# Will this change to a Trainium2 kernel pass its check?

The kernel runs 3 model parts in a row (aimv2, helium, llama1b) on the 8 cores of one Trainium2 chip. It is written with Tile and Bass and kept as a source tree under src/, which a build step joins into one file. The check builds it, runs it in the instruction-level simulator with the race detector on, and compares the outputs with a reference. The source before the change passes.

## The change

~~~diff
--- a/src/common/arena.py
+++ b/src/common/arena.py
@@ -14,18 +14,19 @@
 TWIN2, TWIN2_END = WEIGHTS2 + 8 * K, WEIGHTS2 + 16 * K
 WORK2, WORK2_END = 112 * K, 132 * K
 CONSTS, CONSTS_END = 132 * K, 136 * K
-RECEIVE, RECEIVE_END = 136 * K, 206 * K
-assert RECEIVE_END <= SLAB
+RECEIVE, RECEIVE_END = 136 * K, 199 * K
+GAINS, GAINS_END = 199 * K, 206 * K
+assert GAINS_END <= SLAB
 AIMV2 = SimpleNamespace(
     rows=(0, 1, 2, 3), q=4, k=5, v=6, table=7,
     scores=(0, 1, 2, 3), weights=(4, 7), mix=(5, 6), project=(7, 1, 2, 3),
-    gate=(4, 4, 6, 4), up=(7, 5, 7, 5), hidden=(0, 1), third=(6, 4, 6, 4), down=((4, 5), (2, 3), (2, 3), (2, 3)),
+    gate=(4, 4, 6, 4), up=(5, 5, 7, 5), hidden=(0, 1), third=(3, 4, 6, 4), down=((6, 7), (2, 3), (2, 3), (2, 3)),
     fold=(2, 6, 2, 2), out=(2, 3, 3, 3),
 )
 HELIUM = SimpleNamespace(
-    norm=(1, 0), raw=((6, 7), (6, 7), (4, 5)), swapped=(4, 5, 7), scores=((6, 7), (6, 7), (4, 5)), weights=(0, 1), project=(2, 5, 7),
+    norm=(1, 0), raw=((6, 7), (6, 7), (4, 5)), swapped=(4, 5, 7), scores=((6, 7), (6, 7), (4, 5)), weights=(0, 1), project=(2, 7, 7),
 )
-LLAMA1B = SimpleNamespace(chain=3, qkv=2, past=2, values=2, keys=(6, 2, 6, 2))
+LLAMA1B = SimpleNamespace(chain=3, qkv=2, past=2, values=2, keys=(2, 6, 2, 6))
 class Arena:
     def __init__(self, nc, stack):
         self.nc = nc
--- a/src/common/gains.py
+++ b/src/common/gains.py
@@ -11,9 +11,9 @@
     def __init__(self, arena_, at, end):
         self.raw = {}
         self.raw["entry"], self.end = self.place(arena_, "entry", at, end)
-        at = arena.HIDDEN1
+        at = arena.GAINS
         for name in ("first", "second", "third"):
-            self.raw[name], at = self.place(arena_, name, at, arena.HIDDEN1_END)
+            self.raw[name], at = self.place(arena_, name, at, arena.GAINS_END)
     def place(self, arena_, name, at, end):
         _, rows, step = RAW[name]
         return arena_.place(f"gain_{name}", [rows, step * P], BF16, at, end)
--- a/src/schedule.py
+++ b/src/schedule.py
@@ -75,15 +75,15 @@
         (divide, a, 0), gain(dve, a.wg, range(8)), gain(act, a.wu, range(4)), (warm, 4, 3),
         (project, a, 1), (send_x1, a, 1), (weights, a, 0), (copy, a, 0, act), (mix, a, 0), (warm, 7, 1),
         (project, a, 2), (send_x1, a, 2), (project, a, 3), (send_x1, a, 3), (send_mix, a, 0),
-        (h_loads.load_front, b, [a.x1R[1]]), (h_loads.load_rest, b, [a.x1R[1]]), gain(act, a.wu, range(4, 8)), (gains.turn, 4, 2), (warm, 7, 1),
+        (h_loads.load_front, b, [a.mixR[3]]), (h_loads.load_rest, b, [a.mixR[3]]), gain(act, a.wu, range(4, 8)), (warm, 7, 4),
         (sq, a, 1, dve), (up, a, 1, 0, range(4)), (sums, a, 1), (roots, a, 1), (up, a, 1, 0, range(4, 8)), (halve, a, 1), (activate, a, 1), (up, a, 1, 1),
-        (multiply, a, 1), (warm, 7, 1), (turn, a, 1), (down, a, 1, dve, act), (send_down, a, 1),
+        (multiply, a, 1), (warm, 7, 1), (turn, a, 1), (down, a, 1, dve, act), (send_down, a, 1), (gains.turn, 6, 2),
         (sq, a, 2, dve), (up, a, 2, 0), (h_weights.twice, b), (sums, a, 2), (roots, a, 2), scale(dve, 0, 0, range(4)), (halve, a, 2), (activate, a, 2),
         (up, a, 2, 1), (sq, a, 3, act), scale(dve, 0, 0, range(4, 8)), (multiply, a, 2), (h_weights.angles, b, (4, 5)), (warm, 2, 3), (turn, a, 2),
         scale(act, 1, 0, range(4)), (warm, 2, 4),
         (a_fold.run, a, 1), (a_fold.send, a, 1), scale(dve, 0, 1, range(8)), (project, a, 0), scale(act, 1, 0, range(4, 8)), (down, a, 2, act, act),
         (send_down, a, 2), (h_weights.add_up, b, 0), (up, a, 3, 0), (sums, a, 3), (roots, a, 3), scale(dve, 1, 1, range(8)),
-        (h_weights.add_up, b, 1), (halve, a, 3), (activate, a, 3), (up, a, 3, 1), (send_x1, a, 0), (multiply, a, 3), (warm, 7, 1),
+        (h_weights.add_up, b, 1), (halve, a, 3), (activate, a, 3), (up, a, 3, 1), (send_x1, a, 0), (multiply, a, 3),
     ]
 def helium(k, a, b, c):
     act, dve = k.act, k.dve
@@ -108,16 +108,15 @@
         (scores, b, 1, 0), (scores, b, 1, 1), (warm, 2, 3),
         (exponents, b, 1, 0), (exponents, b, 1, 1),
         (l_loads.load_cache, c, "k", [0, 1], [c.xR, a.ys[3]]), (l_loads.load_cache, c, "v", [0, 1], [c.xR]), (l_loads.load_back, c, [c.xR]), (l_enter.turn, c), (l_enter.gain, c),
-        (l_qkv.products, c, 0), (l_enter.sums, c), (divide, b, 1, 0), (divide, b, 1, 1), (l_enter.roots, c), (l_qkv.scale_tables, c), (l_qkv.products, c, 1),
-        (l_qkv.rotate, c), (weights, b, 1, 0, act), (weights, b, 1, 1, act),
-        (sq, a, b, 2, dve), (products, a, b, 2, 0), (rounded, b, 2, 0), *mix(1, 0), *mix(1, 1), keys[0], (products, a, b, 2, 1), (sums, b, 2), (roots, b, 2),
-        (swap, b, 2, 0), (rotate, b, 2, 0), (l_scores.spread, c), (products, a, b, 2, 2), (rounded, b, 2, 1), keys[1], (swap, b, 2, 1), (values, b, 2), (spread, b, 2), (table, b, 2),
-        (rotate, b, 2, 1), keys[2], keys[3], (scores, b, 2, 0), (scores, b, 2, 1), (l_scores.scores, c), (exponents, b, 2, 0), (exponents, b, 2, 1), (l_scores.exponents, c), (up, a, 0, 1), (warm, 6, 2),
+        (up, a, 0, 1, range(3)), (l_qkv.products, c, 0), (l_enter.sums, c), (divide, b, 1, 0), (divide, b, 1, 1), (l_enter.roots, c), (l_qkv.products, c, 1), (up, a, 0, 1, range(3, 8)), (a_up.multiply, a, 0),
+        (l_qkv.scale_tables, c), (l_qkv.rotate, c), (weights, b, 1, 0, act), (weights, b, 1, 1, act), (turn, a, 0),
+        (sq, a, b, 2, dve), (products, a, b, 2, 0), (rounded, b, 2, 0), *mix(1, 0), *mix(1, 1), (l_scores.spread, c), (down, a, 0, act, act), (send_down, a, 0), keys[0], (products, a, b, 2, 1), (sums, b, 2), (roots, b, 2),
+        (swap, b, 2, 0), (rotate, b, 2, 0), (products, a, b, 2, 2), (rounded, b, 2, 1), keys[1], (swap, b, 2, 1), (values, b, 2), (spread, b, 2), (table, b, 2),
+        (rotate, b, 2, 1), keys[2], keys[3], (scores, b, 2, 0), (scores, b, 2, 1), (l_scores.scores, c), (exponents, b, 2, 0), (exponents, b, 2, 1), (l_scores.exponents, c), (h_project.run, a, b, 1),
         (divide, b, 2, 0), (divide, b, 2, 1), (weights, b, 2, 0, act), (weights, b, 2, 1, dve), *mix(2, 0), *mix(2, 1),
-        (a_up.multiply, a, 0), (l_scores.divide, c), (turn, a, 0), (l_mix.turn, c), (down, a, 0, act, act), (send_down, a, 0), (l_mix.values, c), (l_mix.lift, c), (l_mix.send, c), (a_fold.all_rows, a, 1, dve, 3),
-        (outputs.send_y1, b, 0), (outputs.store_y0, a, 1), (outputs.store_y1, 0),
-        (h_project.run, a, b, 1), (outputs.send_y1, b, 1), (h_project.run_first, a, b, 2), (h_project.run_heads, b, 2, (0, 1)), (outputs.send_y1, b, 2),
-        (fold, a, 0), (l_project.run, b, c), (outputs.send_y2, c), (a_fold.rows, a, 0), (outputs.send_y0, a), (a_fold.all_rows, a, 2, dve, 1), (a_fold.all_rows, a, 3, act, 0),
+        (l_scores.divide, c), (l_mix.turn, c), (l_mix.values, c), (l_mix.lift, c), (l_mix.send, c), (outputs.send_y1, b, 0), (outputs.send_y1, b, 1), (a_fold.all_rows, a, 1, dve, 3),
+        (outputs.store_y0, a, 1), (outputs.store_y1, 0),
+        (h_project.run, a, b, 2), (outputs.send_y1, b, 2), (fold, a, 0), (l_project.run, b, c), (outputs.send_y2, c), (a_fold.rows, a, 0), (outputs.send_y0, a), (a_fold.all_rows, a, 2, dve, 1), (a_fold.all_rows, a, 3, act, 0),
         (outputs.close,), (outputs.store_last, a, b, c),
     ]
 
~~~

## Review

The change moves the gain tiles from HIDDEN1 to a new GAINS region cut from RECEIVE, changes PSUM bank tables and reorders steps. Which byte ranges does src/common/arena.py give, and how does place check them?

~~~text
$ cat -n src/common/arena.py | sed -n '1,80p'
1	from types import SimpleNamespace
2	from src.common.types import BF16, F32, P
3	SLAB = 207 * 1024
4	BANKS = 8
5	K = 1024
6	ENTRY, ENTRY_KEYS, ENTRY_END = 0, 16 * K, 24 * K
7	WEIGHTS1, WEIGHTS1_END = 24 * K, 49 * K
8	WORK1, WORK1_END = 49 * K, 88 * K
9	SOFTMAX1 = WORK1
10	HEADS1 = WORK1 + 8 * K
11	HIDDEN1, HIDDEN1_END = WORK1 + 12 * K, WORK1 + 12 * K + 7040
12	DOWN1 = WORK1_END - 11 * K
13	WEIGHTS2, WEIGHTS2_END = 88 * K, 112 * K
14	TWIN2, TWIN2_END = WEIGHTS2 + 8 * K, WEIGHTS2 + 16 * K
15	WORK2, WORK2_END = 112 * K, 132 * K
16	CONSTS, CONSTS_END = 132 * K, 136 * K
17	RECEIVE, RECEIVE_END = 136 * K, 206 * K
18	assert RECEIVE_END <= SLAB
19	AIMV2 = SimpleNamespace(
20	    rows=(0, 1, 2, 3), q=4, k=5, v=6, table=7,
21	    scores=(0, 1, 2, 3), weights=(4, 7), mix=(5, 6), project=(7, 1, 2, 3),
22	    gate=(4, 4, 6, 4), up=(7, 5, 7, 5), hidden=(0, 1), third=(6, 4, 6, 4), down=((4, 5), (2, 3), (2, 3), (2, 3)),
23	    fold=(2, 6, 2, 2), out=(2, 3, 3, 3),
24	)
25	HELIUM = SimpleNamespace(
26	    norm=(1, 0), raw=((6, 7), (6, 7), (4, 5)), swapped=(4, 5, 7), scores=((6, 7), (6, 7), (4, 5)), weights=(0, 1), project=(2, 5, 7),
27	)
28	LLAMA1B = SimpleNamespace(chain=3, qkv=2, past=2, values=2, keys=(6, 2, 6, 2))
29	class Arena:
30	    def __init__(self, nc, stack):
31	        self.nc = nc
32	        self.slab = stack.enter_context(nc.sbuf_tensor("slab", [P, SLAB // 2], BF16))
33	        self.base = nc.sbuf_base - SLAB
34	        self.bank = [stack.enter_context(nc.psum_tensor(f"bank{i}", [P, 512], F32)) for i in range(BANKS)]
35	        self.used = {}
36	    def place(self, name, shape, dtype, at, end=SLAB):
37	        size = 2 if dtype == BF16 else 4
38	        for n in shape[1:]:
39	            size *= n
40	        assert at % 64 == 0 and at + size <= end, (name, at, size, end)
41	        tensor = self.nc.alloc_sbuf_tensor_at(name, list(shape), dtype, offset=self.base + at)
42	        self.used[name] = (at, at + size)
43	        return tensor, -(-(at + size) // 64) * 64
44	    def lay(self, places, at, end, prefix=""):
45	        out = {}
46	        for name, (shape, dtype) in places.items():
47	            out[name], at = self.place(prefix + name, shape, dtype, at, end)
48	        return out, at
49	def wide(bank):
50	    return bank.bitcast(BF16)
~~~

arena.py gives RECEIVE 136K to 206K before the change; the new end is 199K and gains get 199K to 206K, 7168 bytes; place asserts at line 40 that an item fits its end. How does src/common/gains.py place, load and turn the gains?

~~~text
$ cat -n src/common/gains.py | sed -n '1,80p'
1	from src.common import arena
2	from src.common.types import BF16, P
3	RAW = {
4	    "entry": ("aimv2_g_a", 2, 4),
5	    "first": ("aimv2_g_m", 8, 1),
6	    "second": ("helium_g_a", 2, 8),
7	    "third": ("llama1b_g_a", 1, 16),
8	}
9	GROUPS = (("entry", "first"), ("second", "third"))
10	class Gains:
11	    def __init__(self, arena_, at, end):
12	        self.raw = {}
13	        self.raw["entry"], self.end = self.place(arena_, "entry", at, end)
14	        at = arena.HIDDEN1
15	        for name in ("first", "second", "third"):
16	            self.raw[name], at = self.place(arena_, name, at, arena.HIDDEN1_END)
17	    def place(self, arena_, name, at, end):
18	        _, rows, step = RAW[name]
19	        return arena_.place(f"gain_{name}", [rows, step * P], BF16, at, end)
20	def load(k, name):
21	    source, rows, _ = RAW[name]
22	    raw = k.gains.raw[name]
23	    return (raw, raw[:], k.ins[source][:].rearrange("(a f) -> a f", a=rows))
24	def turn(k, number, which):
25	    nc, bank, columns, ident = k.nc, k.bank[number], getattr(k.consts, f"gains{which}"), k.consts.ident
26	    k.take(k.pe, number)
27	    at, total = 0, columns.shape[1]
28	    for name in GROUPS[which - 1]:
29	        _, rows, step = RAW[name]
30	        raw = k.gains.raw[name]
31	        steps = raw[:].rearrange("a (p b) -> a b p", b=step)
32	        for b in range(step):
33	            one = dict(start=at == 0, stop=at + rows == total)
34	            inst = nc.tensor.matmul(bank[:, at : at + rows], steps[:, b, :], ident[0:rows, 0:rows], **one)
35	            at += rows
36	    mark = k.pe.add(inst)
37	    k.pe.over(*(k.gains.raw[name] for name in GROUPS[which - 1]))
38	    k.dve.wait(mark)
39	    k.give(k.dve.add(nc.vector.tensor_copy(columns[:], bank[:, 0:total])), number, f"gains{which}")
40	    k.dve.over(bank)
~~~

The three gain tiles take 256, 2048 and 4096 bytes, from 199K. Which step order do the first 80 lines of src/schedule.py give before the change?

~~~text
$ cat -n src/schedule.py | sed -n '1,80p'
1	from contextlib import ExitStack
2	from src import outputs
3	from src.aimv2 import attention as a_att
4	from src.aimv2 import fold as a_fold
5	from src.aimv2 import loads as a_loads
6	from src.aimv2 import mlp_down as a_down
7	from src.aimv2 import mlp_up as a_up
8	from src.aimv2 import norm as a_norm
9	from src.aimv2 import plan as a_plan
10	from src.aimv2 import project as a_project
11	from src.aimv2 import qkv as a_qkv
12	from src.common import arena, consts, exchange, gains
13	from src.common.core import Core
14	from src.common.play import CUT, play
15	from src.common.warm import warm
16	from src.helium import attention as h_att
17	from src.helium import loads as h_loads
18	from src.helium import norm as h_norm
19	from src.helium import plan as h_plan
20	from src.helium import project as h_project
21	from src.helium import qkv as h_qkv
22	from src.helium import weights as h_weights
23	from src.llama1b import cache as l_cache
24	from src.llama1b import enter as l_enter
25	from src.llama1b import loads as l_loads
26	from src.llama1b import mix as l_mix
27	from src.llama1b import plan as l_plan
28	from src.llama1b import project as l_project
29	from src.llama1b import qkv as l_qkv
30	from src.llama1b import scores as l_scores
31	def run(tc, ins, outs):
32	    with ExitStack() as stack:
33	        k = Core(tc, ins, outs, stack)
34	        a = a_plan.Plan(k.arena)
35	        b = h_plan.Plan(k.arena, a.receive_end)
36	        c = l_plan.Plan(k.arena, b.work_end, b.receive_end)
37	        k.gains = gains.Gains(k.arena, k.consts.end, arena.CONSTS_END)
38	        k.gathered = outputs.Gathered(k.nc, outs)
39	        buffers = [x[:] for x in a.received + b.received + c.received] + [x[:, :] for x in k.gathered.received]
40	        with exchange.opened(tc, buffers, 32) as k.exchange, tc.manual_schedule():
41	            play(k, "enter", enter(k, a, b, c))
42	            play(k, "aimv2", aimv2(k, a, b, c))
43	            play(k, "helium", helium(k, a, b, c))
44	def enter(k, a, b, c):
45	    dve = k.dve
46	    turn, copy, squares = a_norm.turn, a_norm.copy, a_norm.squares
47	    return [
48	        (a_loads.load_entry, a),
49	        (consts.first,), (warm, 7, 3), CUT,
50	        (consts.rest,), (h_weights.constants, b), CUT,
51	        (a_loads.load_mlp, a), (a_loads.load_own, a), (h_project.load_own, b), (l_loads.load_angles, c),
52	        (warm, 7, 4), (turn, a, 0), (copy, a, 0, dve), (squares, a, 0), (warm, 6, 2), (turn, a, 1), (copy, a, 1, dve), (squares, a, 1), (warm, 6, 2),
53	        (turn, a, 2), (copy, a, 2, dve), (squares, a, 2), (warm, 6, 2), (turn, a, 3), (copy, a, 3, dve), (squares, a, 3), CUT,
54	        (gains.turn, 7, 1), (warm, 6, 5), CUT,
55	        (a_norm.roots, a),
56	    ]
57	def aimv2(k, a, b, c):
58	    act, dve = k.act, k.dve
59	    scores, exponents, copy, mix, send_mix = a_att.scores, a_att.exponents, a_att.copy, a_att.mix, a_att.send
60	    divide, weights = a_att.divide, a_att.weights
61	    project, send_x1 = a_project.run, a_project.send
62	    gain = lambda lane, w, tiles: (a_up.gains, a, lane, w, tiles)
63	    scale = lambda lane, half, part, tiles: (h_weights.scale, b, lane, half, part, tiles)
64	    sq, up, sums, roots = a_up.squares, a_up.products, a_up.sums, a_up.roots
65	    halve, activate, multiply, turn, down, send_down = a_up.halve, a_up.activate, a_up.multiply, a_up.turn, a_down.run, a_down.send
66	    queries, keys, values = a_qkv.copy_queries, a_qkv.copy_keys, a_qkv.copy_values
67	    return [
68	        (a_qkv.gains_qk, a), (a_qkv.gains_v, a), (a_norm.diagonals, a), (a_qkv.products_qk, a),
69	        (a_qkv.products_v, a, range(6)), (queries, a, 1, 1), (keys, a), (queries, a, 2, 2),
70	        (scores, a, 1), (a_qkv.products_v, a, (6, 7)), (scores, a, 2), (scores, a, 3), (exponents, a, 1), (values, a),
71	        (queries, a, 0, 1), (scores, a, 0), (exponents, a, 2),
72	        (warm, 4, 2), (divide, a, 1), (weights, a, 1), (exponents, a, 3), (warm, 5, 2), (copy, a, 1, dve), (mix, a, 1), (send_mix, a, 1),
73	        (divide, a, 2), (weights, a, 2), (warm, 6, 1), (copy, a, 2, act), (exponents, a, 0), (mix, a, 2), (send_mix, a, 2),
74	        (divide, a, 3), (weights, a, 3), (warm, 5, 2), (copy, a, 3, dve), (mix, a, 3), (send_mix, a, 3),
75	        (divide, a, 0), gain(dve, a.wg, range(8)), gain(act, a.wu, range(4)), (warm, 4, 3),
76	        (project, a, 1), (send_x1, a, 1), (weights, a, 0), (copy, a, 0, act), (mix, a, 0), (warm, 7, 1),
77	        (project, a, 2), (send_x1, a, 2), (project, a, 3), (send_x1, a, 3), (send_mix, a, 0),
78	        (h_loads.load_front, b, [a.x1R[1]]), (h_loads.load_rest, b, [a.x1R[1]]), gain(act, a.wu, range(4, 8)), (gains.turn, 4, 2), (warm, 7, 1),
79	        (sq, a, 1, dve), (up, a, 1, 0, range(4)), (sums, a, 1), (roots, a, 1), (up, a, 1, 0, range(4, 8)), (halve, a, 1), (activate, a, 1), (up, a, 1, 1),
80	        (multiply, a, 1), (warm, 7, 1), (turn, a, 1), (down, a, 1, dve, act), (send_down, a, 1),
~~~

Hazards so far: shared bytes at 199K, late gains.turn, and banks. Where does the aimv2 plan put its tiles?

~~~text
$ cat -n src/aimv2/plan.py | sed -n '1,80p'
1	from src.aimv2.config import HIDDEN, KT, PARTS, STEP, TILES, TOKENS
2	from src.common import arena
3	from src.common.places import Places, per
4	from src.common.types import BF16, CORES, F32, P
5	ENTRY = {
6	    **per(TILES, "x", [P, KT * P], BF16),
7	    **per(2, "junk", [P, KT * P], BF16),
8	    "diag": ([P, 2, TILES, P], BF16),
9	    "table": ([P, TOKENS], F32),
10	}
11	TURNED = {"hT": ([P, KT, TOKENS], BF16)}
12	SQUARE = ([P, KT, P], BF16)
13	SQUARE0 = {"sq0": SQUARE}
14	SQUARES = {f"sq{t}": SQUARE for t in range(1, TILES)}
15	WEIGHTS = {
16	    **per(PARTS, "w1", [P, 2, STEP, P], BF16),
17	    "w1v": ([P, KT, P], BF16),
18	    "wo": ([P, KT, P], BF16),
19	    "wg": ([P, KT, HIDDEN], BF16),
20	    "wu": ([P, KT, HIDDEN], BF16),
21	    "wd": ([P, 3, KT * P], BF16),
22	}
23	SOFTMAX = {**per(TILES, "P", [P, TOKENS], BF16), **per(TILES, "PT", [P, TILES, P], BF16)}
24	HEADS = {
25	    "qT": ([P, TOKENS], BF16),
26	    "kT": ([P, TOKENS], BF16),
27	    "v": ([P, TILES, P], BF16),
28	}
29	ROWS = {
30	    **per(2, "tanh", [P, HIDDEN], F32),
31	    **per(2, "gate", [P, HIDDEN], F32),
32	    **per(2, "hid", [P, HIDDEN], BF16),
33	}
34	WORK = {
35	    "xs": ([P, TILES, P], BF16),
36	    **per(TILES, "mixs", [P, P], BF16),
37	    **per(TILES, "x1f", [P, P], F32),
38	    **per(TILES, "x1s", [P, P], BF16),
39	    **per(TILES, "ys", [P, P], BF16),
40	    "yn": ([P, P], BF16),
41	    "ssq": ([P, TILES], F32),
42	    "r": ([P, TILES], F32),
43	    "high": ([P, TILES], BF16),
44	    "low": ([P, TILES], F32),
45	    **per(TILES, "nmax", [P, 1], F32),
46	    **per(TILES, "rsum", [P, 1], F32),
47	    **per(TILES, "rinv", [P, 1], F32),
48	    **per(TILES, "mean", [P, 1], F32),
49	    **per(TILES, "rh", [P, 1], F32),
50	    **per(TILES, "c", [P, 1], F32),
51	}
52	DOWN = {**per(TILES, "dns", [P, KT, P], BF16), **per(TILES, "hidT", [P, 3, P], BF16)}
53	RECEIVE = {
54	    **per(TILES, "mixR", [P, CORES, P], BF16),
55	    **per(TILES, "x1R", [P, CORES, P], BF16),
56	    **per(TILES, "dnR", [P, CORES, P], BF16),
57	    **per(TILES - 1, "zR", [P, CORES, P], BF16),
58	}
59	ROWS_OUT = per(TILES - 1, "yN", [P, CORES, P], BF16)
60	class Plan(Places):
61	    def __init__(self, arena_):
62	        super().__init__(arena_, "a_")
63	        self.at = {}
64	        self.lay(ENTRY, arena.ENTRY, arena.ENTRY_KEYS)
65	        self.lay(TURNED, arena.ENTRY_KEYS, arena.ENTRY_END)
66	        self.lay(SQUARE0, arena.RECEIVE + (TILES + 1) * KT * P * 2, arena.RECEIVE_END)
67	        self.lay(SQUARES, arena.ENTRY_KEYS, arena.ENTRY_END)
68	        self.lay(WEIGHTS, arena.WEIGHTS1, arena.WEIGHTS1_END)
69	        self.lay(SOFTMAX, arena.SOFTMAX1, arena.HEADS1)
70	        self.lay(HEADS, arena.HEADS1, arena.HIDDEN1)
71	        self.lay(ROWS, arena.HIDDEN1, arena.HIDDEN1_END)
72	        self.lay(WORK, arena.HIDDEN1_END, arena.DOWN1)
73	        self.lay(DOWN, arena.DOWN1, arena.WORK1_END)
74	        self.receive_end = self.receive(RECEIVE, arena.RECEIVE, arena.RECEIVE_END)
75	        self.receive_end = self.lay(ROWS_OUT, self.receive_end, arena.RECEIVE_END)
~~~

The aimv2 plan lays received tiles from 136K upward and returns receive_end; sq0 sits inside that span. Where does src/helium/plan.py put its received tiles, and what does it hand on as receive_end?

~~~text
$ cat -n src/helium/plan.py | sed -n '1,70p'
1	from src.common import arena
2	from src.common.places import Places, per
3	from src.common.types import BF16, CORES, F32, P
4	from src.helium.config import HEADS, KT, OUT, OUT_KT, PAIR, TILES
5	WEIGHTS = {
6	    "wq": ([P, KT // PAIR, PAIR * HEADS * P], BF16),
7	    "wkv": ([P, KT // PAIR, PAIR * 2 * P], BF16),
8	    "tq": ([P, KT // PAIR, PAIR * HEADS * P], BF16),
9	    "tkv": ([P, KT // PAIR, PAIR * 2 * P], BF16),
10	    "wo": ([P, OUT_KT, OUT], BF16),
11	}
12	WORK = {
13	    "cosn": ([P, TILES, 64], BF16),
14	    "sinn": ([P, TILES, 64], BF16),
15	    "twice": ([P, 2, TILES, 64, 2], BF16),
16	    "angles": ([P, 2, TILES * P], BF16),
17	    "onesf": ([P, P], F32),
18	    "qkT": ([P, HEADS + 1, TILES * P], BF16),
19	    "v": ([P, TILES, P], BF16),
20	    "own": ([P, OUT // KT], BF16),
21	    **per(TILES, "diag", [P, P], F32),
22	    **per(2, "qkb", [P, 3 * P], BF16),
23	    **per(TILES, "mixsa", [P, P], BF16),
24	    **per(TILES, "mixsb", [P, P], BF16),
25	    **per(TILES, "ys", [P, OUT], BF16),
26	    **per(TILES, "mean", [P, 1], F32),
27	    **per(TILES, "r", [P, 1], F32),
28	    **per(TILES, "rq", [P, 1], F32),
29	    **per(TILES * HEADS, "shift", [P, 1], F32),
30	    **per(TILES * HEADS, "nmax", [P, 1], F32),
31	    **per(TILES * HEADS, "rsum", [P, 1], F32),
32	    **per(TILES * HEADS, "rinv", [P, 1], F32),
33	}
34	SOFTMAX = {**per(3, "P", [P, TILES * P], BF16), **per(3, "PT", [P, TILES, P], BF16)}
35	FOURTH = {"P3": ([P, TILES * P], BF16), "PT3": ([P, TILES, P], BF16)}
36	SQUARES = per(2, "sq", [P, KT, P], BF16)
37	ROTARY = {"turnA": ([P, 3, P], F32), "turnB": ([P, 3, P], F32)}
38	KEYS = {"turnK": ([P, P], F32)}
39	RECEIVE = {
40	    **per(TILES, "mixa", [P, CORES, P], BF16),
41	    **per(TILES, "mixb", [P, CORES, P], BF16),
42	}
43	class Plan(Places):
44	    def __init__(self, arena_, receive_at):
45	        super().__init__(arena_, "h_")
46	        self.at = {}
47	        self.lay(WEIGHTS, arena.WEIGHTS2, arena.WEIGHTS2_END)
48	        self.work_end = self.lay({**WORK, **KEYS}, arena.WORK2, arena.WORK2_END)
49	        self.lay(ROTARY, self.lay(SOFTMAX, arena.SOFTMAX1, arena.HEADS1), arena.HEADS1)
50	        self.lay(FOURTH, arena.WEIGHTS1 + 6 * arena.K, arena.WEIGHTS1 + 8 * arena.K)
51	        self.lay(SQUARES, arena.HEADS1, arena.HIDDEN1)
52	        self.receive_end = self.receive(RECEIVE, receive_at, arena.RECEIVE_END)
~~~

The helium plan follows the aimv2 end. Where does src/llama1b/plan.py place its tiles?

~~~text
$ cat -n src/llama1b/plan.py | sed -n '1,70p'
1	from src.common import arena
2	from src.common.places import Places, per
3	from src.common.types import BF16, CORES, F32, P
4	from src.llama1b.config import GROUP, HEAD, HEADS, KT, OUT, PAIRS, PAST, QUARTERS, ROWS, SEQS, TILES
5	CACHE = {
6	    **per(2, "kc", [P, SEQS // 2, TILES, HEAD], BF16),
7	    "keysT": ([P, PAIRS, PAST], BF16),
8	    "vc": ([P, SEQS, TILES, HEAD], BF16),
9	}
10	FRONT_A = {"wq": ([P, KT, HEADS * HEAD], BF16)}
11	FRONT_B = {"wkv": ([P, 2, KT, HEAD], BF16)}
12	BACK = {"wo": ([P, KT, OUT], BF16)}
13	EARLY = {
14	    "angles": ([1, 2, 32], BF16),
15	    "ownT": ([SEQS, QUARTERS, P], BF16),
16	    "mixq": ([P, QUARTERS, HEAD], BF16),
17	    "trigr": ([P, 2, 2, 32], F32),
18	}
19	TURN_A = {"turnA": ([P, HEADS + 1, HEAD], F32), "vnew": ([SEQS, HEAD], BF16)}
20	TURN_B = {"turnB": ([P, HEADS + 1, HEAD], F32), "knew": ([P, SEQS], BF16)}
21	TURNED = {"turned": ([P, HEADS + 1, HEAD], BF16)}
22	SPREAD = {
23	    "spread": ([P, PAIRS * GROUP], BF16),
24	    "trig": ([P, 2, 2, 32], F32),
25	    "vparts": ([P, HEAD], BF16),
26	}
27	TAIL = {
28	    "sq": ([P, KT, SEQS], BF16),
29	    "xg": ([P, KT, GROUP], BF16),
30	    "weights": ([P, PAST + SEQS], BF16),
31	    "weightsT": ([P, TILES, ROWS], BF16),
32	    "mixs": ([P, 2, SEQS], BF16),
33	    "ys": ([SEQS, OUT], BF16),
34	    "mean": ([P, 1], F32),
35	    "r": ([P, 1], F32),
36	    "nmax": ([P, 3], F32),
37	    "rsum": ([P, 3], F32),
38	    "rinv": ([P, 1], F32),
39	}
40	ENTER = {"xR": ([SEQS, CORES, OUT], BF16)}
41	RECEIVE = {"mixR": ([P, CORES, 2, SEQS], BF16)}
42	class Plan(Places):
43	    def __init__(self, arena_, work_at, receive_at):
44	        super().__init__(arena_, "l_")
45	        self.at = {}
46	        self.lay(CACHE, arena.ENTRY, arena.ENTRY_END)
47	        self.lay(FRONT_A, arena.TWIN2, arena.TWIN2_END)
48	        self.lay(SPREAD, self.lay(FRONT_B, arena.WEIGHTS1, arena.WEIGHTS1 + 4 * arena.K), arena.WEIGHTS1 + 6 * arena.K)
49	        self.lay(BACK, arena.RECEIVE, arena.RECEIVE + 8 * arena.K)
50	        self.lay(EARLY, work_at, arena.WORK2_END)
51	        rows = arena.HIDDEN1
52	        self.lay(TURN_A, rows, rows + 1408)
53	        self.lay(TURN_B, rows + 2 * 1408, rows + 3 * 1408)
54	        self.lay(TURNED, rows + 4 * 1408, rows + 4 * 1408 + 704)
55	        self.receive(ENTER, arena.RECEIVE + 12 * arena.K, arena.RECEIVE_END)
56	        enter = self.received
57	        self.lay(TAIL, self.receive(RECEIVE, receive_at, arena.RECEIVE_END), arena.SLAB)
58	        self.received += enter
~~~

The aimv2 tiles end at 172K (136K + 15 x 2K + 3 x 2K), helium's six of 2K (3 tiles, as its bank tables show) end at 184K, and llama1b mixR and TAIL start there; the limit SLAB allows TAIL above 199K. What numbers does src/llama1b/config.py give, so that the TAIL end is known?

~~~text
$ cat -n src/llama1b/config.py | sed -n '1,30p'
1	SEQS, WIDTH, HEAD, HEADS, PAST = 16, 2048, 64, 4, 512
2	KT = 16
3	TILES = PAST // 128
4	PAIRS = SEQS // 2
5	QUARTERS = 4
6	COLUMNS = (HEADS + 2) * HEAD
7	ROWS = SEQS * HEADS
8	GROUPS, GROUP = 4, 32
9	OUT = 256
10	EPS = 1e-06
11	SCALE = 0.125
12	GAIN = 16
13	STAT = 2
~~~

Placement: mixR of llama1b (512 bytes) and TAIL (512+1024+1088+512+64+512+5x64) run from 184K to 192960, under 203776 = 199K, so no plan tile meets the gains. How does src/common/core.py implement take, give and the marks that guard tiles and banks?

~~~text
$ cat -n src/common/core.py | sed -n '1,80p'
1	from src.common.arena import Arena
2	from src.common.consts import Consts
3	from src.common.lanes import Lanes
4	from src.common.stream import Stream
5	class Core(Lanes):
6	    def __init__(self, tc, ins, outs, stack):
7	        super().__init__(tc)
8	        self.nc, self.ins, self.outs = tc.nc, ins, outs
9	        self.arena = Arena(tc.nc, stack)
10	        self.bank = self.arena.bank
11	        self.consts = Consts(self.arena, self.touched)
12	        self.stream = Stream(tc)
13	        self.exchange = None
14	        self.held, self.busy = {}, set()
15	    def take(self, lane, *names):
16	        self.wait_for(lane, *names)
17	        for name in names:
18	            if isinstance(name, int):
19	                assert name not in self.busy, f"bank {name} is still in use"
20	                self.busy.add(name)
21	    def wait_for(self, lane, *names):
22	        assert not self.busy & set(names), f"of banks {names} one is still in use"
23	        lane.wait(*(self.held.get(name) for name in names))
24	    def give(self, mark, *names):
25	        for name in names:
26	            self.held[name] = mark
27	            self.busy.discard(name)
28	        return mark
~~~

The schedule moves MLP steps of tile 0. Which banks and tiles does src/aimv2/mlp_up.py take, give, read and write in each step?

~~~text
$ cat -n src/aimv2/mlp_up.py | sed -n '1,80p'
1	from src.aimv2.config import EPS, GAIN_M, HID, HIDDEN, KT, STAT, turn_of
2	from src.common import norms
3	from src.common.arena import AIMV2, wide
4	from src.common.types import ACT, ALU, P
5	GATE, UP, TURN = AIMV2.gate, AIMV2.up, AIMV2.hidden
6	def gains(k, p, lane, w, tiles):
7	    for i in tiles:
8	        g = k.consts.gains1[:, GAIN_M + i : GAIN_M + i + 1]
9	        if lane is k.act:
10	            n = lane.add(k.nc.scalar.activation(w[:, i, :], w[:, i, :], ACT.Copy, scale=g))
11	        else:
12	            n = lane.add(lane.engine.tensor_scalar(w[:, i, :], w[:, i, :], g, None, ALU.mult))
13	        p.at["gained", id(w), i] = n
14	    lane.over(w)
15	def squares(k, p, t, lane):
16	    p.at["squared", t] = norms.square(k, lane, p.sq[t][:], p.x1R[t][:])
17	    lane.over(p.x1R[t], p.sq[t])
18	def products(k, p, t, part, tiles=range(KT)):
19	    nc, (number, w) = k.nc, ((GATE[t], p.wg), (UP[t], p.wu))[part]
20	    bank = k.bank[number]
21	    if tiles[0] == 0:
22	        k.take(k.pe, number)
23	    for j in tiles:
24	        k.pe.wait(p.at.get(("gained", id(w), j)))
25	        inst = nc.tensor.matmul(bank[:, 0:HIDDEN], p.x1R[t][:, j, :], w[:, j, :], start=j == 0, stop=j == KT - 1)
26	    p.at["multiplied", t, part] = k.pe.add(inst)
27	    k.pe.over(p.x1R[t], w, bank)
28	def sums(k, p, t):
29	    p.at["summed", t] = norms.sums(k, TURN[turn_of(t) % 2], p.sq[t], STAT, p.at["squared", t])
30	def roots(k, p, t):
31	    p.at["rooted", t] = norms.root(k, TURN[turn_of(t) % 2], p.mean[t], p.rh[t], 4 * EPS, p.at["summed", t])
32	def halve(k, p, t):
33	    k.dve.wait(p.at["rooted", t])
34	    p.at["halved", t] = k.dve.add(k.nc.vector.scalar_tensor_tensor(p.c[t][:], p.rh[t][:], 2.0, p.rh[t][:], ALU.mult, ALU.mult))
35	    k.dve.over(p.rh[t], p.c[t])
36	def activate(k, p, t):
37	    nc, i = k.nc, turn_of(t) % 2
38	    gate = k.bank[GATE[t]]
39	    k.take(k.act, ("tanh", i))
40	    k.act.wait(p.at["multiplied", t, 0], p.at["rooted", t])
41	    n = k.act.add(nc.scalar.activation(p.tanh[i][:], gate[:, 0:HIDDEN], ACT.Tanh, scale=p.rh[t][:]))
42	    k.act.over(p.rh[t])
43	    k.take(k.dve, ("gate", i))
44	    k.dve.wait(n)
45	    n = k.dve.add(nc.vector.scalar_tensor_tensor(p.gate[i][:], p.tanh[i][:], 1.0, gate[:, 0:HIDDEN], ALU.add, ALU.mult))
46	    p.at["gated", t] = k.give(n, GATE[t], ("tanh", i))
47	    k.dve.over(gate, p.tanh[i], p.gate[i])
48	def multiply(k, p, t):
49	    nc, i = k.nc, turn_of(t) % 2
50	    up = k.bank[UP[t]]
51	    k.take(k.dve, ("hid", i))
52	    k.dve.wait(p.at["multiplied", t, 1], p.at["gated", t], p.at["halved", t])
53	    for j, (first, w) in enumerate(HID):
54	        cols = slice(first, first + w)
55	        n = k.dve.add(nc.vector.scalar_tensor_tensor(p.hid[i][:, cols], up[:, cols], p.c[t][:], p.gate[i][:, cols], ALU.mult, ALU.mult))
56	        p.at["hidden", t, j] = n
57	    k.give(n, UP[t], ("gate", i))
58	    k.dve.over(up, p.gate[i], p.c[t], p.hid[i])
59	def turn(k, p, t):
60	    nc, i = k.nc, turn_of(t) % 2
61	    for j, (first, w) in enumerate(HID):
62	        number = (TURN[i], TURN[1 - i], AIMV2.third[t])[j]
63	        out = wide(k.bank[number])[0:w, 0:P]
64	        k.take(k.pe, number)
65	        k.pe.wait(p.at["hidden", t, j])
66	        n = k.pe.add(nc.tensor.transpose(out, p.hid[i][:, first : first + w], k.consts.ident[:]))
67	        k.act.wait(n)
68	        p.at["turned", t, j] = k.give(k.act.add(nc.scalar.copy(p.hidT[t][0:w, j, :], out)), number)
69	        k.act.over(k.bank[number], p.hidT[t])
70	    k.give(n, ("hid", i))
71	    k.pe.over(p.hid[i])
~~~

mlp_up.py takes UP[t] at products part 1 and gives it at multiply; a busy bank trips an assert. The third piece in turn uses the bank in AIMV2.third. How does src/common/play.py cut steps into sections?

~~~text
$ cat -n src/common/play.py | sed -n '1,60p'
1	CUT = "cut"
2	OUTSIDE = ("send", "store", "load", "close")
3	def play(k, name, steps):
4	    inside, count = [], 0
5	    def flush():
6	        nonlocal count
7	        if inside:
8	            with k.section(f"{name}{count}"):
9	                for fn, *args in inside:
10	                    fn(k, *args)
11	            inside.clear()
12	            count += 1
13	    for step in steps:
14	        if step == CUT:
15	            flush()
16	        elif step[0].__name__.split("__")[-1].startswith(OUTSIDE):
17	            flush()
18	            step[0](k, *step[1:])
19	        else:
20	            inside.append(step)
21	    flush()
~~~

Sections end at CUT and at send, store, load and close; the mark of gains.turn was in an earlier section than scale and now shares one, so its wait must exist. How do twice and scale in src/helium/weights.py order themselves after gains.turn?

~~~text
$ cat -n src/helium/weights.py | sed -n '1,80p'
1	from src.common.types import ACT, ALU, P
2	from src.helium.config import GAIN, HEADS, KT, PAIR, TILES
3	Q = HEADS * P
4	def queries(b, j, h):
5	    m, u = divmod(j, PAIR)
6	    return b.wq[:, m, u * Q + h * P : u * Q + (h + 1) * P]
7	def key_or_value(b, j, which):
8	    m, u = divmod(j, PAIR)
9	    at = (which * PAIR + u) * P
10	    return b.wkv[:, m, at : at + P]
11	def scale(k, b, lane, half, part, tiles):
12	    tensor = ((b.wq, b.wkv), (b.tq, b.tkv))[half][part]
13	    k.take(lane, "gains2")
14	    for i in tiles:
15	        m, u = divmod(i, PAIR)
16	        gain = GAIN + 2 * i + half
17	        g = k.consts.gains2[:, gain : gain + 1]
18	        w = tensor[:, m, :].rearrange("p (s u c) -> p s u c", s=2, u=PAIR)[:, :, u, :] if part else tensor[:, m, u * Q : (u + 1) * Q]
19	        if lane is k.act:
20	            n = lane.add(k.nc.scalar.activation(w, w, ACT.Copy, scale=g))
21	        else:
22	            n = lane.add(k.nc.vector.tensor_scalar(w, w, g, None, ALU.mult))
23	        b.at["scaled", half, part, i] = n
24	    lane.over(tensor)
25	def add_up(k, b, part):
26	    low, high = ((b.wq, b.tq), (b.wkv, b.tkv))[part]
27	    for m in range(KT // PAIR):
28	        k.dve.wait(*(b.at.get(("scaled", half, part, PAIR * m + u)) for half in range(2) for u in range(PAIR)))
29	        n = k.dve.add(k.nc.vector.tensor_tensor(low[:, m, :], low[:, m, :], high[:, m, :], ALU.add))
30	        for u in range(PAIR):
31	            b.at["added", part, PAIR * m + u] = n
32	    k.dve.over(low, high)
33	def twice(k, b):
34	    for i, raw in enumerate((b.cosn, b.sinn)):
35	        for s in range(2):
36	            n = k.pool.add(k.nc.gpsimd.tensor_copy(b.twice[:, i, :, :, s], raw[:]))
37	    b.at["twice"] = n
38	    k.pool.over(b.cosn, b.sinn, b.twice)
39	def angles(k, b, numbers):
40	    nc = k.nc
41	    k.pe.wait(b.at["twice"])
42	    for i, number in enumerate(numbers):
43	        bank = k.bank[number]
44	        k.take(k.pe, number)
45	        for t in range(TILES):
46	            source = b.twice[:, i, t, :, :].rearrange("p i s -> p (i s)")
47	            inst = nc.tensor.matmul(bank[:, t : TILES * P : TILES], source, k.consts.ident[:], start=t == 0, stop=t == TILES - 1)
48	        n = k.pe.add(inst)
49	        k.pe.over(b.twice)
50	        k.act.wait(n)
51	        n = k.act.add(nc.scalar.copy(b.angles[:, i, :], bank[:, 0 : TILES * P]))
52	        k.give(n, number, "angles")
53	        k.act.over(bank, b.angles)
54	def constants(k, b):
55	    k.pool.add(k.nc.gpsimd.memset(b.onesf[:], 1.0))
56	    k.pool.over(b.onesf)
~~~

weights.py line 13 takes gains2 in scale, so the new common section still waits; twice uses pool and no gains. That closes the late gains.turn there. Still open: keys[1] now takes bank 6 between products (b, 2, 2) and values. Which bank does src/helium/qkv.py hold there?

~~~text
$ cat -n src/helium/qkv.py | sed -n '1,80p'
1	from src.common import matmul
2	from src.common.arena import HELIUM
3	from src.common.types import ACT, ALU, P
4	from src.helium.config import HEADS, KT, z_tile
5	from src.helium.weights import key_or_value, queries
6	RAW, SWAPPED = HELIUM.raw, HELIUM.swapped
7	Q = HEADS * P
8	def products(k, a, b, t, part):
9	    nc, (first, second) = k.nc, RAW[t]
10	    received, z = z_tile(a, t)
11	    if part < 2:
12	        k.take(k.pe, RAW[t][part])
13	    k.pe.wait(*(b.at.get(("added", min(part, 1), j)) for j in range(KT)))
14	    if part == 0:
15	        for h in range(HEADS):
16	            cols = slice(h * P, (h + 1) * P)
17	            inst = matmul.accumulate(nc, k.bank[first][:, cols], [(queries(b, j, h), z[:, j, :]) for j in range(KT)])
18	    elif part == 1:
19	        inst = matmul.accumulate(nc, k.bank[second][:, P : 2 * P], [(z[:, j, :], key_or_value(b, j, 1)) for j in range(KT)])
20	    else:
21	        inst = matmul.accumulate(nc, k.bank[second][:, 0:P], [(key_or_value(b, j, 0), z[:, j, :]) for j in range(KT)])
22	    b.at["multiplied", t, part] = k.pe.add(inst)
23	    k.pe.over(received, (b.wq, b.wkv)[part > 0], k.bank[RAW[t][part > 0]])
24	def rounded(k, b, t, part):
25	    bank, cols = k.bank[RAW[t][part]], slice(part * Q, part * Q + (Q, P)[part])
26	    if part == 0:
27	        k.take(k.act, ("qkb", t % 2))
28	    k.act.wait(b.at["multiplied", t, 2 * part])
29	    b.at["rounded", t, part] = k.act.add(k.nc.scalar.copy(b.qkb[t % 2][:, cols], bank[:, 0 : (Q, P)[part]]))
30	    k.act.over(bank, b.qkb[t % 2])
31	def swap(k, b, t, part):
32	    number, cols, n = (SWAPPED[t], RAW[t][0])[part], slice(part * Q, part * Q + (Q, P)[part]), (Q, P)[part]
33	    k.take(k.pe, number)
34	    k.pe.wait(b.at["rounded", t, part])
35	    mark = k.pe.add(k.nc.tensor.matmul(k.bank[number][:, 0:n], k.consts.swap[:], b.qkb[t % 2][:, cols], start=True, stop=True))
36	    b.at["swapped", t, part] = k.give(mark, ("qkb", t % 2))
37	    k.pe.over(b.qkb[t % 2], k.bank[number])
38	def values(k, b, t):
39	    bank = k.bank[RAW[t][1]]
40	    k.act.wait(b.at["multiplied", t, 2], b.at["rooted", t])
41	    b.at["scaled", t] = k.act.add(k.nc.scalar.activation(b.v[:, t, :], bank[:, P : 2 * P], ACT.Copy, scale=b.r[t][:]))
42	    k.act.over(bank, b.v, b.r[t])
43	def rotate(k, b, t, part):
44	    nc, dve, n = k.nc, k.dve, (HEADS, 1)[part]
45	    tokens, slots = slice(t * P, (t + 1) * P), slice(part * HEADS, part * HEADS + n)
46	    raw, swapped = RAW[t][part], (SWAPPED[t], RAW[t][0])[part]
47	    heads = lambda number: k.bank[number][:, 0 : n * P].rearrange("p (h c) -> p h c", h=n)
48	    table = lambda i: b.angles[:, i, tokens].unsqueeze(1).to_broadcast([P, n, P])
49	    k.take(dve, ("turned", part), "angles")
50	    dve.wait(b.at["rounded", t, part], b.at["scaled", t] if part else None)
51	    mark = dve.add(nc.vector.tensor_tensor(b.turnA[:, slots, :], heads(raw), table(0), ALU.mult))
52	    k.give(mark, raw)
53	    dve.over(k.bank[raw])
54	    dve.wait(b.at["swapped", t, part])
55	    mark = dve.add(nc.vector.tensor_tensor(b.turnB[:, slots, :], heads(swapped), table(1), ALU.mult))
56	    b.at["half turned", t, part] = k.give(mark, swapped)
57	    dve.over(k.bank[swapped], b.angles)
58	    dve.wait(mark)
59	    if part == 0:
60	        mark = dve.add(nc.vector.tensor_tensor(b.qkT[:, slots, tokens], b.turnA[:, slots, :], b.turnB[:, slots, :], ALU.add))
61	    else:
62	        mark = dve.add(nc.vector.tensor_tensor(b.turnK[:], b.turnA[:, HEADS, :], b.turnB[:, HEADS, :], ALU.add))
63	        dve.wait(mark, b.at["tabled", t])
64	        number = HELIUM.norm[t % 2]
65	        mark = dve.add(nc.vector.tensor_tensor(b.qkT[:, HEADS, tokens], b.turnK[:], k.bank[number][:, 0:P], ALU.mult))
66	        k.give(mark, number)
67	        dve.over(b.turnK, k.bank[number])
68	    b.at["rotated", t] = k.give(mark, ("turned", part))
69	    dve.over(b.qkT, b.turnA, b.turnB)
~~~

qkv.py shows tile 2 on banks 4, 5 and 7, with norm on 1, so keys[1] and keys[3] may take 6. The wait between l_mix.turn and values was not read. Does the changed kernel pass the check?

## Verdict

1. Memory: gains move from HIDDEN1 to 199K (203776). They need 256+2048+4096 bytes of 7168. The plans end lower: aimv2 172K, helium 184K, llama1b TAIL 192960. Closed.
2. gains.turn(6, 2) now shares a section with scale. weights.py line 13 takes "gains2", which core.py line 23 turns into a wait; twice reads no gains. Closed.
3. Tile 0: up holds bank 5 until multiply; no step between takes 5. turn uses 1, 0, 3; tile 0 uses tanh1, gate1 and hid1, while llama1b's turn tiles lie on tanh0, gate0 and hid0. hidT crosses sections under mlp_up.py line 69. Closed, except that enter.roots likely gives bank 3.
4. keys use 2, 6, 2, 6: helium tile 2 holds 4, 5, 7 and 1. project(1) on 7 follows rotate. Closed.
5. Open: l_mix.turn and values now share a section; the wait between them was not read. That weighs most; it likely holds.

Forecast: passes.

## The check

~~~text
tile_stack_aimv2_helium_llama1b.py: 45 modules, 1743 lines
Relative error of output 0 in the simulator: 3.684e-03
Relative error of output 1 in the simulator: 6.046e-03
Relative error of output 2 in the simulator: 7.658e-03
1 passed
~~~

## What the pass rests on

The check passed with errors of at most 7.658e-03. The choice that the late gains.turn(6, 2) needs most is the GAINS region. With the gains laid at HIDDEN1 again and the late turn kept, does the check still pass, or does it catch the overwritten gains?

The separate GAINS region keeps the raw second and third gains intact until gains.turn(6, 2), which now follows the MLP of tile 1. At HIDDEN1 the second gain lies at offsets 256 to 2304 and the third at 2304 to 6400; tanh0 covers 0 to 1408 and gate0 2816 to 4224, and activate of tile 1 writes both before the turn. No wait can restore those bytes, so the matmuls of gains.turn should read another tensor's data.

~~~diff
--- a/src/common/gains.py
+++ b/src/common/gains.py
@@ -11,9 +11,9 @@
     def __init__(self, arena_, at, end):
         self.raw = {}
         self.raw["entry"], self.end = self.place(arena_, "entry", at, end)
-        at = arena.GAINS
+        at = arena.HIDDEN1
         for name in ("first", "second", "third"):
-            self.raw[name], at = self.place(arena_, name, at, arena.GAINS_END)
+            self.raw[name], at = self.place(arena_, name, at, arena.HIDDEN1_END)
     def place(self, arena_, name, at, end):
         _, rows, step = RAW[name]
         return arena_.place(f"gain_{name}", [rows, step * P], BF16, at, end)
~~~

Likely a bad read: the kernel should build, then the simulator should stop at a matmul of gains.turn on gain_second, reporting bytes potentially conflicting with another tensor, likely a_tanh0, with no race detector name.

~~~text
tile_stack_aimv2_helium_llama1b.py: 45 modules, 1743 lines
E   concourse.bass_interp.WorkerFailure: Worker process crashed during simulation: 2 (exit code 1), 3 (exit code 1), 4 (exit code 1), 5 (exit code 1), 6 (exit code 1), 8 (exit code 1)
E   Worker 2 raised RuntimeError: Attempt to read data for sbuf tensor timed_kernel/gain_second_331 (id: 244) accessed memory that's potentially conflicting with
E     - timed_kernel/a_tanh0_140 (debug: Some(OpDebugInfo(OpDebugInfoData { op_name: None, tensorizer_id: None, filename: Some("tile_stack_aimv2_helium_llama1b.py"), lineno: Some(57), bass_funcname: Some("common_arena__Arena.place"), kernel_name: Some("test_tile_stack_aimv2_helium_llama1b:timed_kernel"), 
E    [len(self.mem_ids) = 245]
E   caused by RuntimeError: in instruction I-1044: OpDebugInfo(OpDebugInfoData { op_name: None, tensorizer_id: None, filename: Some("tile_stack_aimv2_helium_llama1b.py"), lineno: Some(496), bass_funcname: Some("common_gains__turn"), kernel_name: Some("test_tile_stack_aimv2_helium_llama1b:timed_kernel"), 
E   (The other workers' errors are in this exception's `raised`, and on stderr.)
1 failed
~~~

## Why

In src/schedule.py the change moves the second gains.turn behind the MLP of tile 1, and so behind activate, which writes tanh0 and gate0. In src/common/gains.py it moves the first, second and third raw gains from HIDDEN1, where src/aimv2/plan.py also lays tanh0 and gate0, to GAINS at 199K. The run that kept the late turn but laid the gains at HIDDEN1 again failed: worker 2's read of gain_second in gains.turn met bytes potentially conflicting with a_tanh0. That bears out the separate region. The runs do not isolate the changed banks, the other moved steps or the mixR[3] load condition. Raw gains sharing HIDDEN1 with tanh0 passed when turned before tile 1's activate and failed when the second turn came after it, while the late turn passed with the gains in their own region.

Read before the verdict: src/common/arena.py:1-80, src/common/gains.py:1-80, src/schedule.py:1-80, src/aimv2/plan.py:1-80, src/helium/plan.py:1-70, src/llama1b/plan.py:1-70, src/llama1b/config.py:1-30, src/common/core.py:1-80, src/aimv2/mlp_up.py:1-80, src/common/play.py:1-60, src/helium/weights.py:1-80, src/helium/qkv.py:1-80.
